# Will this change to a Trainium2 kernel pass its check?

The kernel runs 3 model parts in a row (bitnet, griffin, tinyllama) on the 8 cores of one Trainium2 chip. It is written with Tile and Bass and kept as a source tree under src/, which a build step joins into one file. The check builds it, runs it in the instruction-level simulator with the race detector on, and compares the outputs with a reference. The source before the change passes.

## The change

~~~diff
--- a/src/bitnet/inputs.py
+++ b/src/bitnet/inputs.py
@@ -24,7 +24,7 @@
     nc, a = k.nc, k.arena
     x, ident = a["b_xtok"], a["c_ident"]
     nc.gpsimd.memset(a["b_ss"][:], 1.0)
-    squares(k, (0, 1, 2))
+    squares(k, (0, 1))
     for i0 in range(0, KC, 3):
         n = min(3, KC - i0)
         ps = a.bank("tp", (128, 3, TOKENS), BF16)
@@ -35,7 +35,7 @@
                 )
         for i in range(n):
             dst, g = a["b_xT"][:, i0 + i, :], k.rows.col("b_ga", i0 + i)
-            if (i0 + i) % 2:
+            if i == 1 and i0 > 6:
                 nc.scalar.activation(dst, ps[:, i, :], ACT.Copy, scale=g)
             else:
                 nc.vector.tensor_scalar_mul(dst, ps[:, i, :], g)
~~~

## Review

The change drops token block 2 from the squares call and moves most odd column scalings off the scalar engine in src/bitnet/inputs.py. What do squares and its callers do in this file?

~~~text
$ cat -n src/bitnet/inputs.py | sed -n '1,80p'
1	from concourse import bass
2	from src.bitnet.config import CHUNKS, D, EPS, KC, MAIN, OWN, OWNS, REM0, TILES, TOKENS
3	from src.common.cores import BF16
4	from src.common.layout import own_columns
5	from src.common.mm import ACT
6	from src.common.norms import rstd, spread
7	def load(k):
8	    for t, (t0, n) in enumerate(TILES):
9	        k.stream.load(k.arena["b_xtok"][:n, t, :], k.ins["bitnet_x"][t0 : t0 + n, :], packet=2 * D)
10	def load_tables(k):
11	    for at, name in ((0, "cos"), (2, "sin")):
12	        src, dst = k.ins["bitnet_" + name], k.arena["b_cs"]
13	        k.stream.load(dst[:, :2, at, :], src[:256, :].rearrange("(q t) e -> t q e", t=128))
14	        k.stream.load(dst[:64, 2, at, :], src[256:, :])
15	def load_residual(k):
16	    a, cores, x = k.arena, k.cores, k.ins["bitnet_x"]
17	    main = x[:, bass.ds(cores.rank * MAIN, MAIN)]
18	    for t, (t0, n) in enumerate(TILES):
19	        k.stream.small(a["b_xrtok"][:n, t, :], main[t0 : t0 + n, :])
20	    for c, ((t0, _), own) in enumerate(zip(CHUNKS, OWN)):
21	        rows, cols = bass.ds(cores.half * own + t0, own), bass.ds(cores.pair * 128 + REM0, 128)
22	        k.stream.small(a["b_xrrtok"][:own, c, :], x[rows, cols])
23	def turn(k):
24	    nc, a = k.nc, k.arena
25	    x, ident = a["b_xtok"], a["c_ident"]
26	    nc.gpsimd.memset(a["b_ss"][:], 1.0)
27	    squares(k, (0, 1, 2))
28	    for i0 in range(0, KC, 3):
29	        n = min(3, KC - i0)
30	        ps = a.bank("tp", (128, 3, TOKENS), BF16)
31	        for i in range(n):
32	            for t, (t0, m) in enumerate(TILES):
33	                nc.tensor.transpose(
34	                    ps[:, i, t0 : t0 + m], x[:m, t, (i0 + i) * 128 : (i0 + i + 1) * 128], ident[:m, :m]
35	                )
36	        for i in range(n):
37	            dst, g = a["b_xT"][:, i0 + i, :], k.rows.col("b_ga", i0 + i)
38	            if (i0 + i) % 2:
39	                nc.scalar.activation(dst, ps[:, i, :], ACT.Copy, scale=g)
40	            else:
41	                nc.vector.tensor_scalar_mul(dst, ps[:, i, :], g)
42	def squares(k, tiles):
43	    nc, a = k.nc, k.arena
44	    for t in tiles:
45	        n = TILES[t][1]
46	        nc.scalar.activation(a["b_junk"][:n], a["b_xtok"][:n, t, :], ACT.Square, accum_out=a["b_ss"][:n, t : t + 1])
47	def scale(k):
48	    spread(k, k.arena["b_rb"][:], rstd(k, k.arena["b_ss"][:], D, EPS), TILES)
49	def residual(k):
50	    nc, a = k.nc, k.arena
51	    ident = a["c_ident"]
52	    for m in range(2):
53	        ps = a.bank("tp", (128, TOKENS), BF16)
54	        for t, (t0, n) in enumerate(TILES):
55	            nc.tensor.transpose(ps[:, t0 : t0 + n], own_columns(a["b_xrtok"][:n, t, :], m), ident[:n, :n])
56	        nc.vector.tensor_copy(a["b_xr"][:, m, :], ps[:])
57	    ps = a.bank("tp", (128, OWNS), BF16)
58	    for c, own in enumerate(OWN):
59	        at = c * OWN[0]
60	        nc.tensor.transpose(ps[:, at : at + own], a["b_xrrtok"][:own, c, :], ident[:own, :own])
61	    nc.vector.tensor_copy(a["b_xrr"][:], ps[:])
~~~

In src/bitnet/inputs.py line 26 fills b_ss with 1.0, line 46 writes one column per tile and line 48 reads b_ss through rstd. Tile 2 now keeps 1.0 unless another caller computes it. Where in src are squares, b_ss, b_junk and b_xtok named?

~~~text
$ grep -rnE 'squares|b_ss|b_junk|b_xtok|b_rb\b|inputs\.|TILES =|b_xT\b|b_ga\b' src
src/schedule.py:42:        b_inputs.load(k)
src/schedule.py:43:        b_inputs.load_tables(k)
src/schedule.py:55:    b_inputs.turn(k)
src/schedule.py:58:    b_inputs.load_residual(k)
src/schedule.py:60:    b_inputs.scale(k)
src/schedule.py:73:    b_inputs.residual(k)
src/common/norms.py:12:def own_sums(k, row, squares):
src/common/norms.py:15:    for group in squares:
src/bitnet/config.py:11:TILES = ((0, 128), (128, 128), (256, 64))
src/bitnet/inputs.py:9:        k.stream.load(k.arena["b_xtok"][:n, t, :], k.ins["bitnet_x"][t0 : t0 + n, :], packet=2 * D)
src/bitnet/inputs.py:25:    x, ident = a["b_xtok"], a["c_ident"]
src/bitnet/inputs.py:26:    nc.gpsimd.memset(a["b_ss"][:], 1.0)
src/bitnet/inputs.py:27:    squares(k, (0, 1, 2))
src/bitnet/inputs.py:37:            dst, g = a["b_xT"][:, i0 + i, :], k.rows.col("b_ga", i0 + i)
src/bitnet/inputs.py:42:def squares(k, tiles):
src/bitnet/inputs.py:46:        nc.scalar.activation(a["b_junk"][:n], a["b_xtok"][:n, t, :], ACT.Square, accum_out=a["b_ss"][:n, t : t + 1])
src/bitnet/inputs.py:48:    spread(k, k.arena["b_rb"][:], rstd(k, k.arena["b_ss"][:], D, EPS), TILES)
src/bitnet/plan.py:8:        Buf("b_xtok", (128, 3, D), BF16, B_QKV, B_QKV),
src/bitnet/plan.py:9:        Buf("b_junk", (128, D), BF16, B_QKV, B_QKV),
src/bitnet/plan.py:10:        Buf("b_xT", (128, KC, TOKENS), BF16, B_QKV, B_QKV),
src/bitnet/plan.py:11:        Buf("b_ss", (128, 3), F32, B_QKV, B_QKV),
src/bitnet/plan.py:12:        Buf("b_rb", (128, TOKENS), F32, B_QKV, B_QKV),
src/bitnet/plan.py:63:    r.add("b_ga", 128, KC, lambda k: k.ins["bitnet_g_a"].rearrange("(i q) -> i q", q=128))
src/bitnet/rotary.py:19:        nc.vector.tensor_mul(a[name][:, 0, :], a["b_rb"][:], ps[:])
src/bitnet/qkv.py:17:    xT, w = a["b_xT"], a["b_wkv"]
src/bitnet/qkv.py:26:    nc.vector.tensor_mul(a["b_vT"][:], ps[1][:], a["b_rb"][:])
src/bitnet/qkv.py:38:    xT = a["b_xT"]
~~~

The grep over src shows one call of squares, line 27 of src/bitnet/inputs.py, and no other writer naming b_ss, so column 2 keeps 1.0. Hazards: a wrong token scale, later overflow, a shifted engine order, and PSUM bank release. How do rstd and spread use b_ss?

~~~text
$ cat -n src/common/norms.py | sed -n '1,70p'
1	from src.common.arena import Buf
2	from src.common.consts import ALWAYS
3	from src.common.cores import BF16, F32
4	from src.common.mm import ALU, chain
5	from src.common.rsqrt import rsqrt
6	TILE = 128
7	def buffers():
8	    return [
9	        Buf("n_cols", (TILE, 4, 4), F32, *ALWAYS),
10	        Buf("n_diag", (TILE, 2, 2, TILE), BF16, *ALWAYS),
11	    ]
12	def own_sums(k, row, squares):
13	    nc = k.nc
14	    ps, at = k.arena.bank("misc", (1, 512)), 0
15	    for group in squares:
16	        m = group[0].shape[-1]
17	        chain(nc, ps[:, at : at + m], [(k.arena["c_ones"][:, 0:1], sq) for sq in group])
18	        at += m
19	    nc.vector.tensor_copy(row, ps[:, :at])
20	def share_sums(k, name, row):
21	    rows = k.landing.sums(name, row.shape[-1])
22	    k.exchange.gather((rows, row, "R p n -> S (R p) n"))
23	    return rows
24	def tiles(n):
25	    count = n if n <= TILE else n // 2
26	    return [(t, count) for t in range(0, n, count)]
27	def rstd(k, sums, width, eps, cube=False):
28	    p, j = sums.shape
29	    mean, r, step = (k.arena["n_cols"][:p, i, :j] for i in range(3))
30	    k.nc.vector.tensor_scalar(mean, sums, 1.0 / width, eps, op0=ALU.mult, op1=ALU.add)
31	    rsqrt(k, r, mean, step)
32	    if cube:
33	        k.nc.vector.tensor_mul(step, r, r)
34	        k.nc.vector.tensor_mul(r, step, r)
35	    return r
36	def spread(k, out, r, spans):
37	    nc, a = k.nc, k.arena
38	    ps = a.bank("misc", (128, 512))
39	    for j, (t0, n) in enumerate(spans):
40	        hi, lo = (a["n_diag"][:n, j % 2, i, :n] for i in range(2))
41	        ident, col = a["c_ident"][:n, :n], r[:n, j : j + 1]
42	        nc.vector.tensor_scalar_mul(hi, ident, col)
43	        nc.vector.scalar_tensor_tensor(lo, ident, col, hi, op0=ALU.mult, op1=ALU.subtract)
44	        for i, part in enumerate((hi, lo)):
45	            nc.tensor.matmul(ps[:, t0 : t0 + n], lhsT=a["c_ones"][:n, :], rhs=part, start=i == 0, stop=i == 1)
46	    end = spans[-1][0] + spans[-1][1]
47	    nc.scalar.copy(out, ps[:, :end])
48	class Rstd:
49	    def __init__(self, k, rows, width, eps):
50	        self.k, self.spans = k, tiles(rows.shape[-1])
51	        ps, ones = k.arena.bank("misc", (TILE, 4)), k.arena["c_ones8"][:]
52	        for j, (t0, n) in enumerate(self.spans):
53	            k.nc.tensor.matmul(ps[:n, j : j + 1], lhsT=rows[:, t0 : t0 + n], rhs=ones, start=True, stop=True)
54	        self.r = rstd(k, ps[: self.spans[0][1], : len(self.spans)], width, eps)
55	    def spread(self, out):
56	        spread(self.k, out, self.r, self.spans)
~~~

The one call of squares is known; the order around turn and scale is not. What does src/schedule.py issue before, between and after turn and scale?

~~~text
$ cat -n src/schedule.py | sed -n '1,80p'
1	from concourse import mybir
2	from src.bitnet import attention as b_att
3	from src.bitnet import inputs as b_inputs
4	from src.bitnet import mlp as b_mlp
5	from src.bitnet import output as b_out
6	from src.bitnet import plan as b_plan
7	from src.bitnet import proj as b_proj
8	from src.bitnet import qkv as b_qkv
9	from src.bitnet import rotary as b_rot
10	from src.bitnet.config import SHARED
11	from src.common import consts, landing, norms, stages
12	from src.common.cores import Cores
13	from src.common.exchange import Exchange
14	from src.common.rows import Rows
15	from src.common.weave import weave
16	from src.griffin import gates as g_gates
17	from src.griffin import handover as g_hand
18	from src.griffin import inputs as g_in
19	from src.griffin import mlp as g_mlp
20	from src.griffin import output as g_out
21	from src.griffin import plan as g_plan
22	from src.griffin import proj as g_proj
23	from src.tinyllama import attention as t_att
24	from src.tinyllama import cache as t_cache
25	from src.tinyllama import output as t_out
26	from src.tinyllama import plan as t_plan
27	from src.tinyllama import qkv as t_qkv
28	from src.tinyllama import rotary as t_rot
29	ENGINE = mybir.EngineType
30	ORDERED = {ENGINE.PE, ENGINE.Activation, ENGINE.DVE, ENGINE.Pool, ENGINE.SP}
31	def buffers(rows):
32	    own = consts.buffers() + rows.buffers() + landing.buffers() + norms.buffers()
33	    return own + b_plan.buffers() + g_plan.buffers() + t_plan.buffers()
34	def vectors():
35	    rows = Rows()
36	    for add in (b_plan.rows, g_plan.rows, t_plan.rows):
37	        add(rows)
38	    return rows
39	def run(k):
40	    with k.tc.manual_schedule(engines=ORDERED):
41	        k.rows.load_rows(k, first=True)
42	        b_inputs.load(k)
43	        b_inputs.load_tables(k)
44	        k.cores = Cores(k.nc)
45	        b_qkv.load(k)
46	        b_proj.load(k)
47	        consts.make(k)
48	        with Exchange(k, k.landing.aps() + b_plan.landings(k) + k.outputs.aps()) as k.exchange:
49	            mixes = bitnet_attention(k)
50	            griffin_in = bitnet_mlp(k, mixes)
51	            tinyllama_in = griffin(k, griffin_in)
52	            tinyllama(k, *tinyllama_in)
53	def bitnet_attention(k):
54	    k.rows.turn(k, first=True)
55	    b_inputs.turn(k)
56	    b_att.masks(k)
57	    k.rows.load_rows(k)
58	    b_inputs.load_residual(k)
59	    kv = b_qkv.kv(k)
60	    b_inputs.scale(k)
61	    b_rot.tables(k)
62	    b_mlp.load(k)
63	    q0 = b_qkv.q(k, 0)
64	    b_qkv.trade(k, kv)
65	    b_rot.query_tables(k)
66	    b_qkv.turn_q(k, 0, q0)
67	    for head in (1, SHARED):
68	        b_qkv.turn_q(k, head, b_qkv.q(k, head))
69	    k.arena.enter(stages.B_ATT)
70	    mixes = b_att.attention(k)
71	    k.arena.enter(stages.B_WO)
72	    k.rows.turn(k)
73	    b_inputs.residual(k)
74	    return mixes
75	def bitnet_mlp(k, mixes):
76	    b_mlp.pair_up(k)
77	    x1, y = [], {}
78	    for c in range(2):
79	        b_proj.project(k, c, mixes)
80	        x1.append(b_proj.hand_out(k, c))
~~~

src/common/norms.py lines 27 to 47 turn each b_ss column into a reciprocal root and broadcast all three spans; src/schedule.py line 60 calls scale. For the fill value 1.0, what does rsqrt compute?

~~~text
$ cat -n src/common/rsqrt.py | sed -n '1,60p'
1	from concourse import mybir
2	from src.common.mm import ALU
3	GUESS = 0x5F3759DF
4	STEPS = 3
5	def rsqrt(k, y, x, t):
6	    nc = k.nc
7	    bits = lambda ap: ap.bitcast(mybir.dt.int32)
8	    nc.vector.tensor_scalar(bits(t), bits(x), 1, None, op0=ALU.logical_shift_right)
9	    nc.vector.tensor_scalar(bits(y), bits(t), -1, GUESS, op0=ALU.mult, op1=ALU.add)
10	    for _ in range(STEPS):
11	        nc.vector.scalar_tensor_tensor(t, y, -0.5, y, op0=ALU.mult, op1=ALU.mult)
12	        nc.vector.tensor_mul(t, t, x)
13	        nc.vector.scalar_tensor_tensor(y, t, 1.5, y, op0=ALU.add, op1=ALU.mult)
~~~

The reach of the wrong scale into the softmax is open. How does src/bitnet/attention.py form its masks and hand scores over?

~~~text
$ cat -n src/bitnet/attention.py | sed -n '1,80p'
1	import numpy as np
2	from concourse import bass
3	from src.bitnet.config import CHUNKS, DH, OWN, SHARED, TILES, TOKENS
4	from src.common.consts import MASKED
5	from src.common.cores import BF16
6	from src.common.mm import ACT, ALU
7	JOBS = [(h, t) for h in range(2) for t in range(3)] + [(SHARED, c) for c in range(2)]
8	LAG_TURN, LAG_MIX = 2, 3
9	def masks(k):
10	    nc, m = k.nc, k.arena["b_mask"]
11	    nc.gpsimd.memset(m[:, :128], 0.0)
12	    nc.gpsimd.affine_select(
13	        m[:, :128], m[:, :128], pattern=[[-1, 128]], compare_op=ALU.is_ge, fill=MASKED, base=0, channel_multiplier=1
14	    )
15	    table = np.zeros((2, 128, TOKENS), np.float32)
16	    for half in range(2):
17	        for (t0, n), own in zip(CHUNKS, OWN):
18	            seen = np.arange(n)[None, :] <= np.arange(own)[:, None] + half * own
19	            table[half, :own, t0 : t0 + n] = np.where(seen, 0.0, MASKED)
20	    table = nc.inline_tensor(table, name="shared_head_masks")
21	    nc.gpsimd.dma_start(m[:, 128:], table.ap()[bass.ds(k.cores.half, 1)].rearrange("o t s -> (o t) s"))
22	def slot(k, head):
23	    pair, half = k.cores.pair, k.cores.half
24	    local = pair + 2 if head == SHARED else pair + half * 3 + head
25	    return (local // 4 + half) % 2
26	class Tile:
27	    def __init__(self, k, i):
28	        self.k, self.i = k, i
29	        self.head, t = JOBS[i]
30	        a = k.arena
31	        if self.head == SHARED:
32	            (t0, n), self.rows, at = CHUNKS[t], OWN[t], t * OWN[0]
33	            self.n, self.q, self.at = t0 + n, a["b_qsT"][:, at : at + self.rows], 2 * TOKENS + at
34	            self.mask, self.first = a["b_mask"][: self.rows, 128 + t0 : 128 + t0 + n], t0
35	        else:
36	            t0, self.rows = TILES[t]
37	            self.n, self.q, self.at = t0 + self.rows, a["b_qT"][:, self.head, t0 : t0 + self.rows], self.head * TOKENS + t0
38	            self.mask, self.first = a["b_mask"][: self.rows, : self.rows], t0
39	        self.p = a["b_p"][: self.rows, i % 4, : self.n]
40	        self.blocks = [(b, n) for b, (t0, n) in enumerate(TILES) if t0 < self.n]
41	    def scores(self):
42	        k, nc = self.k, self.k.nc
43	        keys = k.arena["b_kT"][:, bass.ds(slot(k, self.head), 1), : self.n].rearrange("p o t -> p (o t)")
44	        self.ps = k.arena.bank("acc", (128, TOKENS))[: self.rows, : self.n]
45	        nc.tensor.matmul(self.ps, lhsT=self.q, rhs=keys, start=True, stop=False)
46	        ident = k.arena["c_ident"][: self.rows, : self.rows]
47	        nc.tensor.matmul(self.ps[:, self.first :], lhsT=ident, rhs=self.mask, start=False, stop=True)
48	    def softmax(self):
49	        nc = self.k.nc
50	        nmx, *self.sums = (self.k.arena["b_sm"][: self.rows, j, self.i : self.i + 1] for j in range(3))
51	        nc.vector.reduce_max(nmx, self.ps, axis=self.k.X, negate=True)
52	        nc.scalar.activation(self.p, self.ps, ACT.Exp, bias=nmx, accum_out=self.sums[0])
53	    def normalize(self):
54	        total, inv = self.sums
55	        self.k.nc.vector.reciprocal(inv, total)
56	        self.k.nc.vector.tensor_scalar_mul(self.p, self.p, inv)
57	    def turn(self):
58	        nc, a = self.k.nc, self.k.arena
59	        ps = a.bank("tp", (128, 3, 128), BF16)
60	        self.pT = a["b_pT"][:, self.i % 3]
61	        for b, n in self.blocks:
62	            t0 = TILES[b][0]
63	            nc.tensor.transpose(ps[:n, b, : self.rows], self.p[:, t0 : t0 + n], a["c_ident"][: self.rows, : self.rows])
64	        for n, bs in ((128, slice(0, min(2, len(self.blocks)))), (TILES[2][1], slice(2, len(self.blocks)))):
65	            if bs.start < bs.stop:
66	                copy = nc.scalar.copy if self.i % 2 else nc.vector.tensor_copy
67	                copy(self.pT[:n, bs, : self.rows], ps[:n, bs, : self.rows])
68	    def mix(self):
69	        k, a, nc = self.k, self.k.arena, self.k.nc
70	        out = a.bank("acc", (128, 128))[:, : self.rows]
71	        v = a["b_v"][:].rearrange("t s (b e) -> t s b e", e=DH)[:, bass.ds(slot(k, self.head), 1)]
72	        for b, n in self.blocks:
73	            lhsT = v[:n, :, b, :].rearrange("t o e -> t (o e)")
74	            nc.tensor.matmul(
75	                out, lhsT=lhsT, rhs=self.pT[:n, b, : self.rows], start=b == 0, stop=b == len(self.blocks) - 1
76	            )
77	        nc.scalar.copy(a["b_mix"][:, self.at : self.at + self.rows], out)
78	def send(k, head):
79	    at, n = (2 * TOKENS, sum(OWN)) if head == SHARED else (head * TOKENS, TOKENS)
80	    landed = k.landing.data("b_mix", 8 * n, 8 * at).rearrange("p (r n) -> p r n", r=8)
~~~

src/bitnet/rotary.py line 19 multiplies by b_rb. Which of the cosine and sine tables receive that factor?

~~~text
$ cat -n src/bitnet/rotary.py | sed -n '1,60p'
1	from concourse import bass
2	from src.bitnet.config import CHUNKS, OWN, SCALE, TILES, TOKENS
3	from src.common.cores import BF16
4	from src.common.mm import chain
5	def tables(k):
6	    nc, a = k.nc, k.arena
7	    cs = a["b_cs"]
8	    for q, n in ((slice(0, 2), 128), (slice(2, 3), 64)):
9	        nc.gpsimd.tensor_copy(cs[:n, q, 1, :], cs[:n, q, 0, :])
10	        nc.gpsimd.tensor_scalar_mul(cs[:n, q, 3, :], cs[:n, q, 2, :], -1.0)
11	    for i, name in enumerate(("b_cosT", "b_sinT")):
12	        ps = a.bank("tp", (128, TOKENS), BF16)
13	        for t, (t0, n) in enumerate(TILES):
14	            nc.tensor.transpose(
15	                ps[:, t0 : t0 + n],
16	                cs[:n, t, 2 * i : 2 * i + 2, :].rearrange("t h e -> t (h e)"),
17	                a["c_ident"][:n, :n],
18	            )
19	        nc.vector.tensor_mul(a[name][:, 0, :], a["b_rb"][:], ps[:])
20	def query_tables(k):
21	    a = k.arena
22	    for name in ("b_cosT", "b_sinT"):
23	        t = a[name]
24	        k.nc.gpsimd.tensor_scalar_mul(t[:, 1, :], t[:, 0, :], SCALE)
25	        for c, ((t0, _), own) in enumerate(zip(CHUNKS, OWN)):
26	            at = c * OWN[0]
27	            k.nc.vector.tensor_copy(t[:, 2, at : at + own], t[:, 1, bass.ds(k.cores.half * own + t0, own)])
28	def turn(k, dst, ps, row):
29	    nc, a = k.nc, k.arena
30	    n = dst.shape[-1]
31	    k.turns = getattr(k, "turns", -1) + 1
32	    t1, t2 = (a["b_turn"][:, k.turns % 2, i, :n] for i in range(2))
33	    nc.vector.tensor_mul(t1, ps, a["b_cosT"][:, row, :n])
34	    nc.vector.tensor_mul(t2, ps, a["b_sinT"][:, row, :n])
35	    out = a.bank("acc", (128, n))
36	    chain(nc, out[:], [(a["c_ident"][:], t1), (a["c_swap"][:], t2)])
37	    nc.scalar.copy(dst, out[:])
~~~

The grep pointed to src/bitnet/qkv.py lines 17, 26 and 38 as readers of b_xT and b_rb. How do the keys, values and queries take the token scale?

~~~text
$ cat -n src/bitnet/qkv.py | sed -n '1,80p'
1	from concourse import bass
2	from src.bitnet import rotary
3	from src.bitnet.config import CHUNKS, DH, KC, OWN, OWNS, SHARED, TILES, TOKENS
4	from src.common.cores import BF16
5	from src.common.mm import chain, side_by_side
6	from src.common.layout import in_blocks
7	def load(k):
8	    a, half, pair = k.arena, k.cores.half, k.cores.pair
9	    w = {n: in_blocks(k.ins["bitnet_w_" + n]) for n in "kvq"}
10	    for i in range(0, KC, 10):
11	        for j, name in enumerate("kv"):
12	            k.stream.load(a["b_wkv"][:, i : i + 10, j, :], w[name][:, i : i + 10, bass.ds((pair + half) * DH, DH)])
13	    for i in range(0, KC, 10):
14	        k.stream.load(a["b_wq"][:, i : i + 10, :], w["q"][:, i : i + 10, bass.ds(half * 2 * DH, 3 * DH)], packet=6 * DH)
15	def kv(k):
16	    nc, a = k.nc, k.arena
17	    xT, w = a["b_xT"], a["b_wkv"]
18	    ps = [a.bank("acc", (128, TOKENS)) for _ in range(2)]
19	    side_by_side(
20	        nc, [p[:] for p in ps], [[(w[:, i, j, :], xT[:, i, :]) for j in range(2)] for i in range(KC)]
21	    )
22	    return ps
23	def trade(k, ps):
24	    nc, a = k.nc, k.arena
25	    rotary.turn(k, a["b_kT"][:, 0, :], ps[0][:], 0)
26	    nc.vector.tensor_mul(a["b_vT"][:], ps[1][:], a["b_rb"][:])
27	    v, vs = a["b_v"], a.bank("tp", (128, 3 * DH), BF16)
28	    for t, (t0, n) in enumerate(TILES):
29	        nc.tensor.transpose(vs[:n, t * DH : (t + 1) * DH], a["b_vT"][:, t0 : t0 + n], a["c_ident"][:])
30	    parts = ((128, slice(0, 2 * DH)), (TILES[2][1], slice(2 * DH, 3 * DH)))
31	    for n, cols in parts:
32	        nc.scalar.copy(v[:n, 0, cols], vs[:n, cols])
33	    k.exchange.to_sibling(
34	        (a["b_kT"][:, 1, :], a["b_kT"][:, 0, :]), *((v[:n, 1, cols], v[:n, 0, cols]) for n, cols in parts)
35	    )
36	def q(k, head):
37	    a, half = k.arena, k.cores.half
38	    xT = a["b_xT"]
39	    cols = bass.ds((1 - half) * 2 * DH, DH) if head == SHARED else bass.ds(half * DH + head * DH, DH)
40	    w = a["b_wq"][:, :, cols]
41	    ps = a.bank("acc", (128, OWNS if head == SHARED else TOKENS))
42	    if head != SHARED:
43	        chain(k.nc, ps[:], ((w[:, i, :], xT[:, i, :]) for i in range(KC)))
44	        return ps
45	    for c, ((t0, _), own) in enumerate(zip(CHUNKS, OWN)):
46	        tokens, at = bass.ds(half * own + t0, own), c * OWN[0]
47	        chain(k.nc, ps[:, at : at + own], ((w[:, i, :], xT[:, i, tokens]) for i in range(KC)))
48	    return ps
49	def turn_q(k, head, ps):
50	    a = k.arena
51	    dst = a["b_qsT"][:] if head == SHARED else a["b_qT"][:, head, :]
52	    rotary.turn(k, dst, ps[:], 2 if head == SHARED else 1)
~~~

src/bitnet/attention.py lines 51 and 52 subtract the row maximum and qkv.py and rotary.py spread the wrong scale without a division, so overflow now rests on the inputs. The bank hazard is still open. Where in src are the PSUM pools and the numbers of tp, acc and misc buffers set?

~~~text
$ grep -rnE 'tile_pool|bufs=|psum|\.pool' src
src/main.py:29:        sbuf = stack.enter_context(tc.sbuf_pool(name="arena", bufs=1))
src/main.py:30:        psum = {t: stack.enter_context(tc.psum_pool(name="banks_" + t, bufs=n)) for t, n in BANKS.items()}
src/main.py:32:        k.arena = Arena(sbuf, psum, buffers(k.rows))
src/common/arena.py:42:    def __init__(self, sbuf, psum, bufs):
src/common/arena.py:43:        self.sbuf, self.psum = sbuf, psum
src/common/arena.py:58:        return self.psum[tag].tile(list(shape), dtype, name=f"ps_{tag}", tag=tag)
~~~

Whether the output check can see a wrong scale is open. What do the lines of reference.py show of the bitnet norm, inputs and attention?

~~~text
$ grep -rnE 'def |rsqrt|mean|normal|softmax|tol|bitnet' reference.py
8:kernel_name = 'stack_bitnet_griffin_tinyllama'
10:def _draw(key, shape, scale, shift):
11:    return (shift + scale * jax.random.normal(key, shape, jnp.float32)).astype(jnp.bfloat16)
13:def _angles(first, count, width, base):
17:def setup_inputs():
19:    return {'bitnet_x': _draw(ks[0], (320, 2560), 1.0, 0.0), 'bitnet_g_a': _draw(ks[1], (2560,), 0.1, 1.0), 'bitnet_w_q': _draw(ks[2], (2560, 2560), 0.025694, 0.0), 'bitnet_w_k': _draw(ks[3], (2560, 640), 0.025694, 0.0), 'bitnet_w_v': _draw(ks[4], (2560, 640), 0.019764, 0.0), 'bitnet_w_o': _draw(ks[5], (2560, 2560),
21:def _rms(v, gain, eps):
22:    return v * jax.lax.rsqrt(jnp.mean(v * v, axis=-1, keepdims=True) + eps) * gain
24:def _turn_bitnet(v, cos, sin):
29:def _turn_tinyllama(v, cos, sin):
34:def _bitnet(x, g_a, w_q, w_k, w_v, w_o, g_m, w_gate, w_up, w_down, cos, sin):
40:    q = _turn_bitnet(q, cos[:, None, None, :], sin[:, None, None, :])
41:    k = _turn_bitnet(k, cos[:, None, :], sin[:, None, :])
45:    mix = jnp.einsum('kgtr,rke->tkge', jax.nn.softmax(s, axis=-1), val).reshape(320, 2560)
54:def _griffin(x, g_a, w_y, b_y, w_u, b_u, taps, rate, w_r, b_r, w_i, b_i, w_o, b_o, g_m, w_mgate, w_mup, w_mdown):
64:    def step(state, now):
75:def _tinyllama(x, g_a, w_q, w_k, w_v, k_past, v_past, w_o, cos, sin):
86:    mix = jnp.einsum('bkgs,bkse->bkge', jax.nn.softmax(s, axis=-1), vals).reshape(48, 2048)
91:def reference(bitnet_x, bitnet_g_a, bitnet_w_q, bitnet_w_k, bitnet_w_v, bitnet_w_o, bitnet_g_m, bitnet_w_gate, bitnet_w_up, bitnet_w_down, bitnet_cos, bitnet_sin, griffin_g_a, griffin_w_y, griffin_b_y, griffin_w_u, griffin_b_u, griffin_taps, griffin_rate, griffin_w_r, griffin_b_r, griffin_w_i, griffin_b_i, griffin_w
92:    y0 = _bitnet(bitnet_x, bitnet_g_a, bitnet_w_q, bitnet_w_k, bitnet_w_v, bitnet_w_o, bitnet_g_m, bitnet_w_gate, bitnet_w_up, bitnet_w_down, bitnet_cos, bitnet_sin)
~~~

reference.py draws bitnet_x as unit normal over 320 by 2560, and line 22 normalises by the root of the row's mean square plus eps. Do tokens 256 to 319 reach an output, and is any unbounded function on their path?

~~~text
$ cat -n reference.py | sed -n '21,98p'
21	def _rms(v, gain, eps):
22	    return v * jax.lax.rsqrt(jnp.mean(v * v, axis=-1, keepdims=True) + eps) * gain
23	
24	def _turn_bitnet(v, cos, sin):
25	    n = cos.shape[-1]
26	    lo, hi, rest = (v[..., :n].copy(), v[..., n:2 * n].copy(), v[..., 2 * n:].copy())
27	    return jnp.concatenate([lo * cos - hi * sin, hi * cos + lo * sin, rest], axis=-1)
28	
29	def _turn_tinyllama(v, cos, sin):
30	    n = cos.shape[-1]
31	    lo, hi, rest = (v[..., :n].copy(), v[..., n:2 * n].copy(), v[..., 2 * n:].copy())
32	    return jnp.concatenate([lo * cos - hi * sin, hi * cos + lo * sin, rest], axis=-1)
33	
34	def _bitnet(x, g_a, w_q, w_k, w_v, w_o, g_m, w_gate, w_up, w_down, cos, sin):
35	    x, g_a, w_q, w_k, w_v, w_o, g_m, w_gate, w_up, w_down, cos, sin = (a.astype(jnp.float32) for a in (x, g_a, w_q, w_k, w_v, w_o, g_m, w_gate, w_up, w_down, cos, sin))
36	    h = _rms(x, g_a, 1e-06)
37	    q = (h @ w_q).reshape(320, 5, 4, 128)
38	    k = (h @ w_k).reshape(320, 5, 128)
39	    val = (h @ w_v).reshape(320, 5, 128)
40	    q = _turn_bitnet(q, cos[:, None, None, :], sin[:, None, None, :])
41	    k = _turn_bitnet(k, cos[:, None, :], sin[:, None, :])
42	    s = jnp.einsum('tkge,rke->kgtr', q, k) * 0.088388348
43	    gap = jnp.arange(320)[:, None] - jnp.arange(320)[None, :]
44	    s = jnp.where(gap >= 0, s, -jnp.inf)
45	    mix = jnp.einsum('kgtr,rke->tkge', jax.nn.softmax(s, axis=-1), val).reshape(320, 2560)
46	    y = mix @ w_o
47	    x = x + y
48	    h = _rms(x, g_m, 1e-06)
49	    hid = jnp.square(jnp.maximum(h @ w_gate, 0.0)) * (h @ w_up)
50	    y = hid @ w_down
51	    x = x + y
52	    return x.astype(jnp.bfloat16)
53	
54	def _griffin(x, g_a, w_y, b_y, w_u, b_u, taps, rate, w_r, b_r, w_i, b_i, w_o, b_o, g_m, w_mgate, w_mup, w_mdown):
55	    x, g_a, w_y, b_y, w_u, b_u, taps, rate, w_r, b_r, w_i, b_i, w_o, b_o, g_m, w_mgate, w_mup, w_mdown = (a.astype(jnp.float32) for a in (x, g_a, w_y, b_y, w_u, b_u, taps, rate, w_r, b_r, w_i, b_i, w_o, b_o, g_m, w_mgate, w_mup, w_mdown))
56	    h = _rms(x, g_a, 1e-06)
57	    side = jax.nn.gelu(h @ w_y + b_y, approximate=True)
58	    u = h @ w_u + b_u
59	    wide = jnp.pad(u, ((3, 0), (0, 0)))
60	    u = sum((wide[j:j + 256, :] * taps[j] for j in range(4)))
61	    keep = jnp.exp(-8.0 * jax.nn.sigmoid(u @ w_r + b_r) * jax.nn.softplus(rate))
62	    feed = jnp.sqrt(1.0 - keep * keep) * jax.nn.sigmoid(u @ w_i + b_i) * u
63	
64	    def step(state, now):
65	        state = now[0] * state + now[1]
66	        return (state, state)
67	    _, trail = jax.lax.scan(step, jnp.zeros_like(u[0]), (keep, feed))
68	    x = x + trail * side @ w_o + b_o
69	    h = _rms(x, g_m, 1e-06)
70	    hid = jax.nn.gelu(h @ w_mgate, approximate=True) * (h @ w_mup)
71	    y = hid @ w_mdown
72	    x = x + y
73	    return x.astype(jnp.bfloat16)
74	
75	def _tinyllama(x, g_a, w_q, w_k, w_v, k_past, v_past, w_o, cos, sin):
76	    x, g_a, w_q, w_k, w_v, k_past, v_past, w_o, cos, sin = (a.astype(jnp.float32) for a in (x, g_a, w_q, w_k, w_v, k_past, v_past, w_o, cos, sin))
77	    h = _rms(x, g_a, 1e-06)
78	    q = (h @ w_q).reshape(48, 4, 8, 64)
79	    k = (h @ w_k).reshape(48, 4, 64)
80	    val = (h @ w_v).reshape(48, 4, 64)
81	    q = _turn_tinyllama(q, cos[:, None, None, :], sin[:, None, None, :])
82	    k = _turn_tinyllama(k, cos[:, None, :], sin[:, None, :])
83	    keys = jnp.concatenate([k_past, k[:, :, None, :]], axis=2)
84	    vals = jnp.concatenate([v_past, val[:, :, None, :]], axis=2)
85	    s = jnp.einsum('bkge,bkse->bkgs', q, keys) * 0.125
86	    mix = jnp.einsum('bkgs,bkse->bkge', jax.nn.softmax(s, axis=-1), vals).reshape(48, 2048)
87	    y = mix @ w_o
88	    x = x + y
89	    return x.astype(jnp.bfloat16)
90	
91	def reference(bitnet_x, bitnet_g_a, bitnet_w_q, bitnet_w_k, bitnet_w_v, bitnet_w_o, bitnet_g_m, bitnet_w_gate, bitnet_w_up, bitnet_w_down, bitnet_cos, bitnet_sin, griffin_g_a, griffin_w_y, griffin_b_y, griffin_w_u, griffin_b_u, griffin_taps, griffin_rate, griffin_w_r, griffin_b_r, griffin_w_i, griffin_b_i, griffin_w_o, griffin_b_o, griffin_g_m, griffin_w_mgate, griffin_w_mup, griffin_w_mdown, tinyllama_g_a, tinyllama_w_q, tinyllama_w_k, tinyllama_w_v, tinyllama_k_past, tinyllama_v_past, tinyllama_w_o, tinyllama_cos, tinyllama_sin):
92	    y0 = _bitnet(bitnet_x, bitnet_g_a, bitnet_w_q, bitnet_w_k, bitnet_w_v, bitnet_w_o, bitnet_g_m, bitnet_w_gate, bitnet_w_up, bitnet_w_down, bitnet_cos, bitnet_sin)
93	    y1 = _griffin(y0[:256, :2048], griffin_g_a, griffin_w_y, griffin_b_y, griffin_w_u, griffin_b_u, griffin_taps, griffin_rate, griffin_w_r, griffin_b_r, griffin_w_i, griffin_b_i, griffin_w_o, griffin_b_o, griffin_g_m, griffin_w_mgate, griffin_w_mup, griffin_w_mdown)
94	    y2 = _tinyllama(y1[208:, :2048], tinyllama_g_a, tinyllama_w_q, tinyllama_w_k, tinyllama_w_v, tinyllama_k_past, tinyllama_v_past, tinyllama_w_o, tinyllama_cos, tinyllama_sin)
95	    return (y0, y1, y2)
~~~

The grep pointed to src/main.py lines 29 to 32 for the pools. What are the bank counts?

~~~text
$ cat -n src/main.py | sed -n '1,60p'
1	from contextlib import ExitStack
2	from types import SimpleNamespace
3	from concourse import mybir
4	from src.common.arena import Arena
5	from src.common.landing import Landing
6	from src.common.outputs import Outputs
7	from src.common.stream import Stream
8	from src.griffin.plan import VECTORS
9	from src.schedule import buffers, run, vectors
10	ALL = ("core_a", "core_b", "hbm")
11	PAIR = ("core_a", "core_b")
12	BANKS = {"acc": 5, "tp": 2, "misc": 1}
13	def input_shard_spec():
14	    columns = [f"griffin_w_{n}" for n in ("y", "u", "r", "i", "o", "mgate", "mup")]
15	    columns += ["bitnet_w_gate", "bitnet_w_up", "griffin_taps", "tinyllama_w_o"]
16	    rows = ["bitnet_w_down", "griffin_w_mdown"]
17	    by_pair = ["bitnet_w_q"] + [f"tinyllama_w_{n}" for n in "qkv"]
18	    vectors = [f"griffin_{n}" for n in VECTORS] + ["tinyllama_g_a"]
19	    caches = ("tinyllama_k_past", "tinyllama_v_past")
20	    return (
21	        dict.fromkeys(columns, (None, ALL))
22	        | dict.fromkeys(rows, (ALL, None))
23	        | dict.fromkeys(by_pair, (None, PAIR))
24	        | dict.fromkeys(vectors, (ALL,))
25	        | dict.fromkeys(caches, ("hbm", PAIR, None, None))
26	    )
27	def tile_stack_bitnet_griffin_tinyllama_kernel(tc, ins, outs):
28	    with ExitStack() as stack:
29	        sbuf = stack.enter_context(tc.sbuf_pool(name="arena", bufs=1))
30	        psum = {t: stack.enter_context(tc.psum_pool(name="banks_" + t, bufs=n)) for t, n in BANKS.items()}
31	        k = SimpleNamespace(tc=tc, nc=tc.nc, ins=ins, outs=outs, rows=vectors(), X=mybir.AxisListType.X, marks={})
32	        k.arena = Arena(sbuf, psum, buffers(k.rows))
33	        k.rows.k, k.stream, k.landing, k.outputs = k, Stream(k), Landing(k), Outputs(k, 2)
34	        run(k)
~~~

Does the check show wrong values for the last 64 tokens?

## Verdict

1. inputs.py line 27, the one call of squares in src, loses tile 2 (tokens 256 to 319). Some odd scalings move from scalar to vector.
2. Before, line 46 wrote column 2 of b_ss over the 1.0 of line 26. Now 1.0 remains: initialised, so no bad read.
3. norms.py line 30 makes the mean 1/2560 + 1e-06, about 0.00039; rsqrt gives about 50.5. With unit normal bitnet_x (reference.py line 19) the true factor is about 1.
4. norms.py lines 39 to 47 spread it into b_rb; rotary.py line 19 and qkv.py line 26 put it in q, k and v. Softmax does not cancel it, and y0 returns all 320 rows: it fires.
5. NaN or inf: attention.py lines 51 and 52 subtract the row maximum. Values about 50 times too large likely stay finite. The later rows are masked from earlier ones, so y1 and y2 (reference.py lines 93 and 94) likely stay right.
6. Order: there are 2 tp banks (main.py line 12). Vector now drains more, but each group's transposes are still issued before its drains, and those before the next group's transposes, so likely no cycle.

Forecast: wrong values.

## The check

~~~text
tile_stack_bitnet_griffin_tinyllama.py: 41 modules, 1674 lines
Relative error of output 0 in the simulator: 2.643e+01
Relative error of output 1 in the simulator: 6.934e-03
Relative error of output 2 in the simulator: 6.990e-03
E   AssertionError: relative error 2.642888e+01 > 2e-2 in output 0
E   assert 26.4288847728059 < 0.02
1 failed
~~~

## Finding the cause

The check shows wrong values: output 0 is off by 26.43, while outputs 1 and 2 are within 2e-2. Does a square of tile 2 placed after the loop of turn, ahead of scale, bring output 0 within 2e-2?

The assertion names output 0, relative error 26.43 against 2e-2; outputs 1 and 2 are at about 0.007. The change cut src/bitnet/inputs.py line 27 to squares(k, (0, 1)), and no other line of src calls squares. Column 2 of b_ss therefore keeps the 1.0 of line 26. src/common/norms.py line 30 turns it into a mean of 1/2560 + 1e-06, and rsqrt gives about 50.5 in place of about 1. scale spreads that to tokens 256 to 319 of b_rb, which src/bitnet/rotary.py line 19 and src/bitnet/qkv.py line 26 multiply into q, k and v. reference.py lines 93 and 94 take later inputs from rows below 256, which agrees with outputs 1 and 2 staying right.

~~~diff
--- a/src/bitnet/inputs.py
+++ b/src/bitnet/inputs.py
@@ -39,6 +39,7 @@
                 nc.scalar.activation(dst, ps[:, i, :], ACT.Copy, scale=g)
             else:
                 nc.vector.tensor_scalar_mul(dst, ps[:, i, :], g)
+    squares(k, (2,))
 def squares(k, tiles):
     nc, a = k.nc, k.arena
     for t in tiles:
~~~

The kernel likely passes. Tile 2's sum is written on scalar after the bank drains of turn and before rstd reads b_ss; the two earlier squares and the lighter scalar share of the drains stay as the change set them. Output 0 likely returns to below 2e-2, near the other two.

~~~text
tile_stack_bitnet_griffin_tinyllama.py: 41 modules, 1675 lines
Relative error of output 0 in the simulator: 5.388e-03
Relative error of output 1 in the simulator: 6.934e-03
Relative error of output 2 in the simulator: 6.990e-03
1 passed
~~~

## Why

In src/bitnet/inputs.py the change left squares(k, (0, 1)) as the one call of squares, so column 2 of b_ss kept the 1.0 of the memset. rstd in src/common/norms.py makes that a mean of 1/2560 plus 1e-06 and takes the reciprocal root, about 50.5, where unit normal inputs give about 1. Through b_rb this factor enters the query, key and value of tokens 256 to 319, and output 0 was off by 26.43. The second run differs by one line, squares(k, (2,)) at the end of turn, with the changed engine choice kept; output 0 was at 0.005388 and the check passed.

The kernel failed when token tile 2 had no sum of squares in b_ss, and held when the sums of all three tiles were issued before scale.

Read before the verdict: src/bitnet/inputs.py:1-80, src/common/norms.py:1-70, src/schedule.py:1-80, src/common/rsqrt.py:1-60, src/bitnet/attention.py:1-80, src/bitnet/rotary.py:1-60, src/bitnet/qkv.py:1-80, reference.py:21-98, src/main.py:1-60.
